# Will this change to a Trainium2 kernel pass its check?

The kernel runs 3 model parts in a row (sdxl, openelm, qwen317) on the 8 cores of one Trainium2 chip. It is written with Tile and Bass and kept as a source tree under src/, which a build step joins into one file. The check builds it, runs it in the instruction-level simulator with the race detector on, and compares the outputs with a reference. The source before the change passes.

## The change

~~~diff
--- a/src/common/stream.py
+++ b/src/common/stream.py
@@ -6,8 +6,6 @@
 def in_columns(tensor, part, source, n=2):
     width = source.shape[-1] // n
     return [(tensor, part[..., width * i:width * i + width], source[..., width * i:width * i + width]) for i in range(n)]
-def by_row(tensor, part, source):
-    return [(tensor, part[:, :, j], source[:, :, j]) for j in range(source.shape[2])]
 class Stream:
     def __init__(self, k, loads):
         self.k, self.loads, self.i = k, loads, 0
--- a/src/openelm/ffn.py
+++ b/src/openelm/ffn.py
@@ -3,7 +3,7 @@
 from src.common.kernel import Act
 from src.common.matmul import gated, partial_sums
 from src.common.order import section
-from src.common.warm import paced, warm
+from src.common.warm import warm
 from src.openelm.config import KT, ROWS, SENT, TOKENS
 from src.qwen317 import rows as intake
 def up(s, banks):
@@ -36,8 +36,7 @@
     with section(k, "openelm_ffn") as s:
         s.act.eng.preload_act_table(Act.Silu)
         intake.start(s)
-        warm(s, 3, "e_ffn")
-        paced(s, 5, "e_ffn")
+        warm(s, 1, "e_ffn")
         s.dve.did(s.dve.eng.memset(t["e_hid"][64:128, len(ROWS) - 1, :], 0.0))
         banks = Banks(s, "e_ffn")
         ready = up(s, banks)
--- a/src/qwen317/config.py
+++ b/src/qwen317/config.py
@@ -1,5 +1,6 @@
 EPS = 1e-6
 KT = 16
+ORDER = [8 * a + 4 * g + j for a in range(2) for j in range(4) for g in range(2)]
 HALF = 384
 HIDDEN = 6
 
--- a/src/qwen317/ffn.py
+++ b/src/qwen317/ffn.py
@@ -6,18 +6,18 @@
 from src.common.order import section
 from src.common.outputs import store
 from src.common.warm import paced, warm
-from src.qwen317.config import HALF, HIDDEN, KT
+from src.qwen317.config import HALF, HIDDEN, ORDER
 def gains(s):
     t = s.k.t
     src = t["q_hR"][:].rearrange("p r (j q n) -> p j q r n", j=4, q=3)
-    out = []
-    for i in range(16):
+    out = {}
+    for n, i in enumerate(ORDER):
         q, j = i // 4, i % 4
         dst, g = t["q_hT"][:, i, :].rearrange("p (r n) -> p r n", r=8), vec(s.k, "qwen317_g_m", 4 * j + q)
-        if i % 2:
-            out.append((s.act, s.act.did(s.act.eng.activation(dst, src[:, j, q % 3], Act.Copy, scale=g))))
+        if n % 2:
+            out[i] = s.act, s.act.did(s.act.eng.activation(dst, src[:, j, q % 3], Act.Copy, scale=g))
         else:
-            out.append((s.dve, s.dve.did(s.dve.eng.tensor_scalar(out=dst, in0=src[:, j, q % 3], scalar1=g, scalar2=None, op0=Alu.mult))))
+            out[i] = s.dve, s.dve.did(s.dve.eng.tensor_scalar(out=dst, in0=src[:, j, q % 3], scalar1=g, scalar2=None, op0=Alu.mult))
     return out
 def up(s, ready):
     k, t, pe, dve = s.k, s.k.t, s.pe, s.dve
@@ -25,10 +25,10 @@
     banks = t.banks("q_ffn", "gated")
     def products(a):
         cols = slice(HALF * a, HALF * a + HALF)
-        for i in range(KT):
+        for i in ORDER:
             pe.wait(*ready[i])
             for ps, w in zip(banks[2 * a:2 * a + 2], ("q_wg", "q_wu")):
-                inst = pe.eng.matmul(ps[:, 0:HALF], t["q_hT"][:, i, :], t[f"{w}{i // 8}"][:, i % 8, cols], start=i == 0, stop=i == KT - 1)
+                inst = pe.eng.matmul(ps[:, 0:HALF], t["q_hT"][:, i, :], t[f"{w}{4 * (i // 8) + i % 4}"][:, i % 8 // 4, cols], start=i == ORDER[0], stop=i == ORDER[-1])
         counts.append(pe.did(inst))
     def hidden(a):
         cols = slice(HALF * a, HALF * a + HALF)
@@ -66,14 +66,14 @@
     t = k.t
     with section(k, "qwen_ffn") as s:
         s.act.eng.preload_act_table(Act.Silu)
-        s.early(s.act, t["q_hT"][:, 1, 0:1], t["q_sil"][:, 0, 0:1])
-        s.early(s.dve, t["q_hT"][:, 0, 0:1], t["q_hn"][:, 0:1])
+        s.early(s.act, t["q_hT"][:, ORDER[1], 0:1], t["q_sil"][:, 0, 0:1])
+        s.early(s.dve, t["q_hT"][:, ORDER[0], 0:1], t["q_hn"][:, 0:1])
         s.seal(s.act, s.dve)
         warm(s, 5, "q_ffn")
         paced(s, 7, "q_ffn")
-        s.touch(t.bank("q_ffn", "spare"), "q_wg0", "q_wu0", "q_wg1")
+        s.touch(t.bank("q_ffn", "spare"), *(f"q_wg{i}" for i in range(8)), "q_wu0", "q_wu1")
         down(s, *up(s, gains(s)))
-        s.finished(s.pe, t["q_hT"], t["q_wg0"], t["q_wg1"], t["q_wu0"], t["q_wu1"], t["q_hn"], t["q_hid"], t["q_wdn0"], t["q_wdn1"], t["ident"])
+        s.finished(s.pe, t["q_hT"], *(t[f"q_w{n}{i}"] for n in "gu" for i in range(8)), t["q_hn"], t["q_hid"], t["q_wdn0"], t["q_wdn1"], t["ident"])
         others = k.pair[0], k.pair[2], k.pair[3]
         s.finished(s.act, t["q_hR"], t["q_hT"], t["vecs1"], t["q_sil"], t["epsc"], *others)
         s.finished(s.dve, t["q_hR"], t["q_hT"], t["vecs1"], t["q_sil"], t["q_hn"], t["q_hid"], *others)
--- a/src/qwen317/intake.py
+++ b/src/qwen317/intake.py
@@ -18,8 +18,7 @@
         v, m = rms_turn(s, ps, n, t["ste"], t.bank("q_intake", "small"), t.bank("q_intake", "turned"), EPS, "q_intake")
         out = t["q_hS"][:].rearrange("p (j q) n -> p j q n", j=4)
         dve.wait(pe, m)
-        for j in range(4):
-            n = dve.did(dve.eng.tensor_copy(out[:, j], v[:, j, 0:96].rearrange("p (q n) -> p q n", q=3)[:, :, 0:16]))
+        n = dve.did(dve.eng.tensor_copy(out, v[:, :, 0:96].rearrange("p j (q n) -> p j q n", q=3)[:, :, :, 0:16]))
         s.ready(dve, n, t["q_hS"])
         s.ready(s.act, ffn.total(s), t["y1"])
         dve.wait(pe)
--- a/src/qwen317/loads.py
+++ b/src/qwen317/loads.py
@@ -1,12 +1,12 @@
-from src.common.stream import by_row, in_columns, runs
+from src.common.stream import in_columns, runs
 def loads(k):
     t, ins = k.t, k.ins
     out = {}
-    for i in range(2):
-        for n in ("gate", "up"):
-            w, dst = runs(ins["qwen317_w_" + n], 4, 4), t[f"q_w{n[0]}{i}"]
-            for j, load in enumerate(by_row(dst, dst[:].rearrange("p (g j) n -> p g j n", j=4), w[:, 2 * i:2 * i + 2])):
-                out[f"q_{n}{4 * i + j}"] = [load]
+    for n in ("gate", "up"):
+        w = runs(ins["qwen317_w_" + n], 4, 4)
+        for i in range(8):
+            dst = t[f"q_w{n[0]}{i}"]
+            out[f"q_{n}{i}"] = [(dst, dst[:], w[:, 2 * (i // 4):2 * (i // 4) + 2, i % 4])]
     w = ins["qwen317_w_down"].rearrange("(a p b) n -> a p b n", a=2, b=3)
     for a in range(2):
         for i, load in enumerate(in_columns(t[f"q_wdn{a}"], t[f"q_wdn{a}"][:], w[a])):
--- a/src/qwen317/plan.py
+++ b/src/qwen317/plan.py
@@ -5,8 +5,8 @@
     "q_sum": [("sums", (2, 3), ()), ("spare", (4,), ())],
 }
 REGIONS = [
-    *((f"q_wg{i}", 12288 * i, [128, 8, 768], BF16, "s_rs", "q_ffn") for i in range(2)),
-    *((f"q_wu{i}", 24576 + 12288 * i, [128, 8, 768], BF16, "e_ag", "q_ffn") for i in range(2)),
+    *((f"q_wg{i}", 3072 * i, [128, 2, 768], BF16, "s_rs", "q_ffn") for i in range(8)),
+    *((f"q_wu{i}", 24576 + 3072 * i, [128, 2, 768], BF16, "e_ag", "q_ffn") for i in range(8)),
     *((f"q_wdn{a}", 105472 + 12288 * a, [128, 3, 2048], BF16, "e_rs", "q_ffn") for a in range(2)),
     ("pickQ", 211136, [128, 64], F32, "s_ffn", "q_sum"),
     ("q_hR", 147456, [128, 8, 192], BF16, "q_ag", "q_ffn"),
--- a/src/schedule.py
+++ b/src/schedule.py
@@ -32,12 +32,12 @@
             send_next()
             with section(k, "sums") as s:
                 consts.make_sums(s)
-        stream.go("gate0", sent=["opS0a", "opS0b", "opS0c", "opS1a", "opS1b", "ckvS"])
+        stream.go("gate0", "gate1", sent=["opS0a", "opS0b", "opS0c", "opS1a", "opS1b", "ckvS"])
         cross_kv.halves(k)
         with cross.exchange(k) as exchange:
             rows.first(k)
             exchange.rows()
-            stream.go("gate1", "up0", got=["h2Ra", "h2Rb"], behind=True)
+            stream.go("up0", got=["h2Ra", "h2Rb"], behind=True)
             cross.run(k)
             exchange.sums()
             stream.go("up1", sent=["coS0", "coS1"], got=["coR0", "coR1"])
@@ -47,19 +47,19 @@
             stream.go("down0", "down1", "e_qkv", "e_wo0", "e_wo1", "e_gate", sent=["h3Sa"])
             ffn.run(k)
             exchange.hidden_sums()
-            stream.go("e_wo2", "e_up", sent=["rsS0", "rsS1", "rsS2", "rsS3a", "rsS3b"])
+            stream.go("e_wo2", *q("gate", 0, 1), sent=["rsS0", "rsS1", "rsS2", "rsS3a", "rsS3b"])
             hand_over.run(k)
             exchange.keys()
-            stream.go("e_down", *q("gate", 0, 2), sent=["e_kvS"])
+            stream.go("e_up", "e_down", *q("gate", 1, 2), sent=["e_kvS"])
             e_attn.run(k)
             exchange.next_gather()
         with e_ffn.exchange(k):
-            stream.go(*q("gate", 2, 8), *q("up", 0, 2), sent=["e_hSa", "e_hSb"])
+            stream.go(*q("gate", 2, 8), *q("up", 0, 1), sent=["e_hSa", "e_hSb"])
             e_ffn.run(k)
-        stream.go(*q("up", 2, 6), sent=["e_rsS0", "e_rsS1a", "e_rsS1b"])
+        stream.go(*q("up", 1, 3), sent=["e_rsS0", "e_rsS1a", "e_rsS1b"])
         q_intake.run(k)
         q_ffn.gather(k)
-        stream.go(*q("up", 6, 8), *q("down", 0, 4), behind=True)
+        stream.go(*q("up", 3, 8), *q("down", 0, 4), behind=True)
         q_intake.store_out(k)
         q_ffn.run(k)
         q_ffn.exchange(k)
--- a/src/sdxl/attn.py
+++ b/src/sdxl/attn.py
@@ -106,14 +106,17 @@
         put = source.take()
         warm(s, 3, "attn", "idle", cut=2)
         heads.turn(8)
+        s.pe.wait(s.act, max(put, heads.exp[9]))
+        heads.project(0, (0,), (2,))
+        heads.project(1, (0,), (0, 1))
         heads.mix(1)
         heads.turn(9)
-        s.pe.wait(s.act, max(put, heads.exp[9]))
-        heads.project(0, (0,), (2,))
+        heads.project(0, (1,))
         heads.mix(2)
-        heads.project(0, (1,))
+        heads.project(1, (1,), (0, 1))
         heads.project(0, (2,))
-        heads.project(1, (0, 1, 2))
+        heads.project(1, (2,), (0, 1))
+        heads.project(1, (0, 1, 2), (2, 3))
         warm(s, 2, "attn", "idle", cut=2)
         s.finished(s.pe, "qT", "kTo", "kTr", "qT2", "kTo2", "kTr2", "vo", "vr", "P", "PT", "ident", "mixS", "s_wo", "memT", "s_wckv")
         s.seal(s.act, s.dve)
~~~

## Review

The diff splits q_wg and q_wu into eight tiles each and shifts the loads in schedule.py and the touch and finished lists in src/qwen317/ffn.py. This look asks: where do the gate and up matmuls wait for the weights, and which tiles does touch name before the change?

~~~text
$ cat -n src/qwen317/ffn.py | sed -n '1,80p'
1	from src.common.arena import BF16
2	from src.common.consts import vec
3	from src.common.exchange import ALL, all_gather, issue, to_owners, to_rank_zero
4	from src.common.kernel import Act, Alu
5	from src.common.matmul import accumulate, gated
6	from src.common.order import section
7	from src.common.outputs import store
8	from src.common.warm import paced, warm
9	from src.qwen317.config import HALF, HIDDEN, KT
10	def gains(s):
11	    t = s.k.t
12	    src = t["q_hR"][:].rearrange("p r (j q n) -> p j q r n", j=4, q=3)
13	    out = []
14	    for i in range(16):
15	        q, j = i // 4, i % 4
16	        dst, g = t["q_hT"][:, i, :].rearrange("p (r n) -> p r n", r=8), vec(s.k, "qwen317_g_m", 4 * j + q)
17	        if i % 2:
18	            out.append((s.act, s.act.did(s.act.eng.activation(dst, src[:, j, q % 3], Act.Copy, scale=g))))
19	        else:
20	            out.append((s.dve, s.dve.did(s.dve.eng.tensor_scalar(out=dst, in0=src[:, j, q % 3], scalar1=g, scalar2=None, op0=Alu.mult))))
21	    return out
22	def up(s, ready):
23	    k, t, pe, dve = s.k, s.k.t, s.pe, s.dve
24	    counts, done = [], {}
25	    banks = t.banks("q_ffn", "gated")
26	    def products(a):
27	        cols = slice(HALF * a, HALF * a + HALF)
28	        for i in range(KT):
29	            pe.wait(*ready[i])
30	            for ps, w in zip(banks[2 * a:2 * a + 2], ("q_wg", "q_wu")):
31	                inst = pe.eng.matmul(ps[:, 0:HALF], t["q_hT"][:, i, :], t[f"{w}{i // 8}"][:, i % 8, cols], start=i == 0, stop=i == KT - 1)
32	        counts.append(pe.did(inst))
33	    def hidden(a):
34	        cols = slice(HALF * a, HALF * a + HALF)
35	        gate, up_ = ((None, ps[:, 0:HALF], counts[a]) for ps in banks[2 * a:2 * a + 2])
36	        n = gated(s, None, gate, up_, t["q_sil"][:, a, :], 0, t["q_hn"][:, cols], Act.Silu)
37	        pe.wait(dve, n)
38	        if a:
39	            s.ready(dve, n, k.pair[1])
40	        ps = t.bank("q_ffn", "turned", a).bitcast(BF16)[:, 0:HALF].rearrange("p (b n) -> p b n", b=3)
41	        for b in range(3):
42	            inst = pe.eng.transpose(ps[:, b, :], t["q_hn"][:, HALF * a + b:HALF * a + HALF:3], t["ident"][:, :])
43	        n = dve.take(pe, pe.did(inst), t["q_hid"][:, 3 * a:3 * a + 3, :], ps)
44	        done.update({3 * a + b: (dve, n) for b in range(3)})
45	    products(0)
46	    products(1)
47	    s.touch(t.bank("q_ffn", "spare"), "q_wdn0")
48	    hidden(0)
49	    return done, lambda: hidden(1)
50	def down(s, ready, second):
51	    t, half = s.k.t, HIDDEN // 2
52	    banks = [t.bank("q_ffn", "down", n) for n in range(4)]
53	    part = lambda n, steps, **ends: accumulate(s, banks[n], lambda i: t["q_hid"][:, i, :], lambda i: t[f"q_wdn{i // half}"][:, i % half, 512 * n:512 * n + 512],
54	                                               steps, ready=ready, **ends)
55	    part(0, range(half), last=False)
56	    second()
57	    for n in range(1, 4):
58	        part(n, range(half), last=False)
59	    for n in range(4):
60	        lane, out = (s.dve, s.act)[n % 2], t[f"q_rsS{n}"]
61	        s.ready(lane, lane.take(s.pe, part(n, range(half, HIDDEN), first=False), out[:], banks[n]), out)
62	def gather(k):
63	    t = k.t
64	    all_gather(k, [(t["q_hR"][:], t["q_hS"][:].rearrange("p a n -> p (a n)"))], 4, output=(t["y1R"], t["y1"]))
65	def run(k):
66	    t = k.t
67	    with section(k, "qwen_ffn") as s:
68	        s.act.eng.preload_act_table(Act.Silu)
69	        s.early(s.act, t["q_hT"][:, 1, 0:1], t["q_sil"][:, 0, 0:1])
70	        s.early(s.dve, t["q_hT"][:, 0, 0:1], t["q_hn"][:, 0:1])
71	        s.seal(s.act, s.dve)
72	        warm(s, 5, "q_ffn")
73	        paced(s, 7, "q_ffn")
74	        s.touch(t.bank("q_ffn", "spare"), "q_wg0", "q_wu0", "q_wg1")
75	        down(s, *up(s, gains(s)))
76	        s.finished(s.pe, t["q_hT"], t["q_wg0"], t["q_wg1"], t["q_wu0"], t["q_wu1"], t["q_hn"], t["q_hid"], t["q_wdn0"], t["q_wdn1"], t["ident"])
77	        others = k.pair[0], k.pair[2], k.pair[3]
78	        s.finished(s.act, t["q_hR"], t["q_hT"], t["vecs1"], t["q_sil"], t["epsc"], *others)
79	        s.finished(s.dve, t["q_hR"], t["q_hT"], t["vecs1"], t["q_sil"], t["q_hn"], t["q_hid"], *others)
80	def exchange(k):
~~~

The gate and up matmuls of line 31 follow pe.wait(*ready[i]) on gains; old line 74 touches q_wg0, q_wu0 and q_wg1, and the new list leaves out q_wu2 to q_wu7. From the import of section on line 6, this look asks: what do touch, early, seal and finished do in src/common/order.py?

~~~text
$ cat -n src/common/order.py | sed -n '1,80p'
1	from contextlib import contextmanager
2	from concourse import mybir
3	class Lane:
4	    def __init__(self, name, eng, sem):
5	        self.name, self.eng, self.sem = name, eng, sem
6	        self.start()
7	    def start(self):
8	        self.n, self.seen = 0, {}
9	    def did(self, inst):
10	        inst.then_inc(self.sem, 1)
11	        self.n += 1
12	        return self.n
13	    def wait(self, lane, n=None):
14	        n = lane.n if n is None else n
15	        if self.seen.get(lane.name, 0) < n:
16	            self.eng.wait_ge(lane.sem, n)
17	            self.seen[lane.name] = n
18	    def copy(self, out, src, scale=None):
19	        if self.name == "act":
20	            return self.did(self.eng.copy(out, src) if scale is None else self.eng.activation(out, src, mybir.ActivationFunctionType.Copy, scale=scale))
21	        if scale is None:
22	            return self.did(self.eng.tensor_copy(out, src))
23	        return self.did(self.eng.tensor_scalar(out=out, in0=src, scalar1=scale, scalar2=None, op0=mybir.AluOpType.mult))
24	    def take(self, pe, n, out, src, scale=None):
25	        self.wait(pe, n)
26	        return self.copy(out, src, scale)
27	class Section:
28	    def __init__(self, k, done):
29	        self.k, self.done, self.last, self.sealed = k, done, [], []
30	        self.pe, self.act, self.dve, self.pool = (k.lanes[n] for n in ("pe", "act", "dve", "pool"))
31	        for lane in k.lanes.values():
32	            lane.start()
33	    def ready(self, lane, n, *tensors):
34	        self.done.setdefault((lane.sem, n), []).extend(t[:] for t in tensors)
35	    def finished(self, lane, *tensors):
36	        self.last.append((lane, [self.k.t[t] if isinstance(t, str) else t for t in tensors]))
37	    def early(self, lane, *parts):
38	        for part in parts:
39	            if lane.name == "act":
40	                lane.did(lane.eng.copy(part, self.k.t["epsc"][0:part.shape[0], 0:1]))
41	            else:
42	                lane.did(lane.eng.memset(part, 0.0))
43	        lane.wait(lane)
44	    def touch(self, bank, *tensors):
45	        for t in tensors:
46	            col = self.k.t[t][:, 0, 0:1]
47	            self.pe.eng.matmul(bank[0:1, 0:1], col, col, start=True, stop=True)
48	    def seal(self, *lanes):
49	        self.sealed += lanes
50	    def close(self):
51	        for lane in self.sealed:
52	            mark = self.k.t["seal_" + lane.name]
53	            lane.did(lane.eng.copy(mark[:], self.k.t["epsc"][0:1, 0:1]) if lane.name == "act" else lane.eng.memset(mark[:], 0.0))
54	            self.finished(lane, mark)
55	        for lane, tensors in self.last:
56	            self.ready(lane, lane.n, *tensors)
57	@contextmanager
58	def section(k, name):
59	    done = {}
60	    with k.tc.tile_critical(name=name, done=done):
61	        s = Section(k, done)
62	        yield s
63	        s.close()
~~~

The diff groups stream.go calls differently and drops by_row from src/common/stream.py. This look asks: how does Stream.go issue each load, on which queue, and how do sent, got and behind order it?

~~~text
$ cat -n src/common/stream.py | sed -n '1,60p'
1	RING = 6
2	def tiles(w, p=128):
3	    return w.rearrange("(k p) n -> p k n", p=p)
4	def runs(w, groups, tiles):
5	    return w.rearrange("(g p j) n -> p g j n", g=groups, j=tiles)
6	def in_columns(tensor, part, source, n=2):
7	    width = source.shape[-1] // n
8	    return [(tensor, part[..., width * i:width * i + width], source[..., width * i:width * i + width]) for i in range(n)]
9	def by_row(tensor, part, source):
10	    return [(tensor, part[:, :, j], source[:, :, j]) for j in range(source.shape[2])]
11	class Stream:
12	    def __init__(self, k, loads):
13	        self.k, self.loads, self.i = k, loads, 0
14	        self.sems = [k.tc.alloc_semaphore(f"stream{i}") for i in range(RING)]
15	    def issue(self, done, steps):
16	        sp, counts = self.k.sp, [0] * RING
17	        for step in steps:
18	            for tensor, part, source in self.loads[step]:
19	                r = self.i % RING
20	                if counts[r]:
21	                    sp.wait_ge(self.sems[r], counts[r])
22	                sp.dma_start(out=part, in_=source).then_inc(self.sems[r], 16)
23	                counts[r] += 16
24	                done.setdefault((self.sems[r], counts[r]), []).append(tensor[:])
25	                self.i += 1
26	    def go(self, *steps, sent=(), got=(), behind=False):
27	        got = (*got, *["mark"] * behind)
28	        k, done = self.k, {}
29	        with k.tc.tile_critical(name="stream_" + steps[0], done=done):
30	            for name in sent:
31	                k.sp.clobber_nop([k.sp.lower_ap(k.t[name][:])])
32	            for name in got:
33	                k.sp.keepalive_nop([k.sp.lower_ap(k.t[name][:])])
34	            self.issue(done, steps)
35	            next(iter(done.values())).extend(k.t[name][:] for name in (*sent, *got))
~~~

touch issues one matmul per tile on column 0, finished registers one final count for each tile, and Stream.issue waits on a ring of six semaphores with counts starting at 0 per go. Following tile_critical on line 60 of order.py: where is it defined in the library?

~~~text
$ grep -rnE 'tile_critical|def clobber_nop|def keepalive_nop|critical.*(wait|sem)' lib/concourse
(library or docs, not printed)
~~~

The diff keeps stages s_rs, e_ag and q_ffn on q_wg and q_wu while it moves loads in src/schedule.py. This look asks: which REGIONS entries of src/ have SBUF offsets below 49152, and over which stages do they live?

~~~text
$ grep -rnE '^ +\*?\(*f?"[A-Za-z0-9_{}]+", ([0-9]{1,5}|[0-9]+ [+*] [^,]*), \[' src
src/sdxl/plan.py:14:    ("s_wq", 0, [128, 10, 320], BF16, "setup", "s_self"),
src/sdxl/plan.py:15:    ("s_wk", 6400, [128, 10, 320], BF16, "setup", "s_self"),
src/sdxl/plan.py:16:    ("s_wv", 12800, [128, 10, 320], BF16, "setup", "s_self"),
src/sdxl/plan.py:17:    ("s_wckv", 19200, [128, 2, 16, 160], BF16, "setup", "s_self"),
src/sdxl/plan.py:18:    ("s_wo", 29440, [128, 3, 1280], BF16, "setup", "s_self"),
src/sdxl/plan.py:19:    *((f"opS0{c}", 47360 + 1024 * i, [128, n], BF16, "s_self", "s_mix") for i, (c, n) in enumerate(zip("abc", (512, 512, 256)))),
src/sdxl/plan.py:20:    *((f"opS1{c}", 49920 + 1280 * i, [128, 640], BF16, "s_self", "s_mix") for i, c in enumerate("ab")),
src/sdxl/plan.py:21:    ("s_wcq", 60160, [128, 10, 640], BF16, "setup", "s_rows"),
src/sdxl/plan.py:22:    ("s_wco", 72960, [128, 5, 1280], BF16, "setup", "s_rows"),
src/sdxl/plan.py:23:    ("s_wg", 0, [128, 10, 640], BF16, "s_mix", "s_ffn"),
src/sdxl/plan.py:24:    ("s_wu", 12800, [128, 10, 640], BF16, "s_mix", "s_ffn"),
src/sdxl/plan.py:29:    ("norm4", 25600, [128, 4, 640], BF16, "s_rows", "s_rows"),
src/sdxl/plan.py:31:    *((f"opR{m}", 37120 + 2560 * m, [128, 1280], BF16, "s_self", "s_oproj") for m in range(2)),
src/sdxl/plan.py:37:    *((f"x{j}", 156672 + 2560 * j, [128, 1280], BF16, "setup", "s_self") for j in range(2)),
src/sdxl/plan.py:38:    *((f"xn{j}", 161792 + 2560 * j, [128, 1280], BF16, "s_self", "s_self") for j in range(2)),
src/sdxl/plan.py:48:    ("mixS", 52480, [128, 3, 256], BF16, "setup", "s_self"),
src/sdxl/plan.py:53:    ("ckT", 92160 + 1280, [128, 5, 128], BF16, "s_rows", "s_rows"),
src/sdxl/plan.py:54:    ("c_xn", 94720, [128, 640], BF16, "s_rows", "s_rows"),
src/sdxl/plan.py:55:    *((f"{n}H", 90880 + 1280 * i, [128, 640], BF16, "s_oproj", "s_rows") for i, n in enumerate(("ck", "cv"))),
src/sdxl/plan.py:56:    *((f"h2{x}a", 85760 + 1280 * i, [128, 2, 3, 64], BF16, "s_rows", "s_rows") for i, x in enumerate("SR")),
src/sdxl/plan.py:57:    *((f"h2{x}b", 86528 + 1280 * i, [128, 2, 2, 64], BF16, "s_rows", "s_rows") for i, x in enumerate("SR")),
src/sdxl/plan.py:58:    *((f"co{x}{b}", 88320 + 640 * (2 * i + b), [128, 320], BF16, "s_rows", "s_rows") for i, x in enumerate("SR") for b in range(2)),
src/sdxl/plan.py:59:    ("cqT", 96000, [128, 10, 64], BF16, "s_rows", "s_rows"),
src/sdxl/plan.py:60:    ("cmT", 97280, [128, 10, 64], BF16, "s_rows", "s_rows"),
src/sdxl/plan.py:61:    ("cP", 98560, [128, 10, 128], BF16, "s_rows", "s_rows"),
src/sdxl/plan.py:68:    *((f"rsS{m}", 194560 + 2560 * m, [128, 1280], BF16, "s_ffn", "s_rs") for m in range(3)),
src/sdxl/plan.py:69:    *((f"rsS3{c}", 202240 + 1280 * i, [128, 640], BF16, "s_ffn", "s_rs") for i, c in enumerate("ab")),
src/qwen317/plan.py:8:    *((f"q_wg{i}", 12288 * i, [128, 8, 768], BF16, "s_rs", "q_ffn") for i in range(2)),
src/qwen317/plan.py:9:    *((f"q_wu{i}", 24576 + 12288 * i, [128, 8, 768], BF16, "e_ag", "q_ffn") for i in range(2)),
src/qwen317/plan.py:10:    *((f"q_wdn{a}", 105472 + 12288 * a, [128, 3, 2048], BF16, "e_rs", "q_ffn") for a in range(2)),
src/qwen317/plan.py:14:    ("y2R", 53248, [64, 8, 512], BF16, "q_ffn", "end"),
src/qwen317/plan.py:20:    *((f"q_rsS{n}", 194560 + 1024 * n, [128, 512], BF16, "q_ffn", "q_rs") for n in range(4)),
src/common/consts.py:26:    ("turnXf", 54272, [128, 128], F32, "setup", "s_self"),
src/common/consts.py:27:    ("turnX", 54784, [128, 128], BF16, "setup", "s_oproj"),
src/openelm/plan.py:10:    ("e_wq", 25600, [128, 12, 768], BF16, "s_ag", "e_in"),
src/openelm/plan.py:11:    ("e_wkv", 44032, [128, 2, 12, 192], BF16, "s_ag", "e_in"),
src/openelm/plan.py:12:    ("e_wo", 53248, [128, 6, 1536], BF16, "s_ag", "e_attn"),
src/openelm/plan.py:13:    ("e_wg", 71680, [128, 12, 448], BF16, "s_ag", "e_ffn"),
src/openelm/plan.py:14:    ("e_wu", 82432, [128, 12, 448], BF16, "s_rs", "e_ffn"),
src/openelm/plan.py:15:    ("e_wdn", 93184, [128, 4, 1536], BF16, "s_ag", "e_ffn"),
(42 lines in all)
~~~

The grep listed tile_critical at tile_rust.pyi:849; plan.py places q_wg at 0 to 24576, where s_wg and s_wu end at s_ffn, and q_wu from 24576, where e_wq and e_wkv end at e_in. The diff regroups loads in src/schedule.py: which sections stand before and after each regrouped go?

~~~text
$ cat -n src/schedule.py | sed -n '1,76p'
1	from src.common import consts, setup
2	from src.common.order import section
3	from src.common.stream import Stream
4	from src.openelm import attn as e_attn, ffn as e_ffn, hand_over, loads as e_loads, plan as e_plan, tables
5	from src.qwen317 import ffn as q_ffn, intake as q_intake, loads as q_loads, plan as q_plan
6	from src.sdxl import attn, cross, cross_kv, ffn, loads as s_loads, plan as s_plan, qkv, rows
7	STEPS = ["setup", "s_self", "s_ckv", "s_mix", "s_oproj", "s_cq", "s_rows", "s_ag", "s_ffn", "s_rs", "e_in", "e_kv", "e_attn", "e_ag", "e_ffn", "e_rs",
8	         "q_in", "q_ag", "q_ffn", "q_rs", "q_sum", "end"]
9	def plan(k):
10	    for table in (consts.REGIONS, s_plan.REGIONS, e_plan.REGIONS, q_plan.REGIONS):
11	        k.t.place_all(table)
12	    for table in (s_plan.BANKS, e_plan.BANKS, q_plan.BANKS):
13	        k.t.plan_banks(table)
14	    return Stream(k, s_loads.loads(k) | e_loads.loads(k) | q_loads.loads(k))
15	def q(what, a, b):
16	    return [f"q_{what}{i}" for i in range(a, b)]
17	def run(k):
18	    stream = plan(k)
19	    with k.tc.manual_schedule():
20	        setup.load_first(k)
21	        stream.go("x", "qkv")
22	        with section(k, "constants") as s:
23	            consts.make(s)
24	        stream.go("ckv", "wo")
25	        setup.load_rows(k)
26	        stream.go("wcq", "wco")
27	        qkv.run(k)
28	        qkv.exchange(k)
29	        with attn.exchange(k) as send_next:
30	            setup.load(k)
31	            attn.run(k)
32	            send_next()
33	            with section(k, "sums") as s:
34	                consts.make_sums(s)
35	        stream.go("gate0", sent=["opS0a", "opS0b", "opS0c", "opS1a", "opS1b", "ckvS"])
36	        cross_kv.halves(k)
37	        with cross.exchange(k) as exchange:
38	            rows.first(k)
39	            exchange.rows()
40	            stream.go("gate1", "up0", got=["h2Ra", "h2Rb"], behind=True)
41	            cross.run(k)
42	            exchange.sums()
43	            stream.go("up1", sent=["coS0", "coS1"], got=["coR0", "coR1"])
44	            rows.last(k)
45	            exchange.gather()
46	            setup.burst(k, "small_tables", k.pool, tables.small_loads(k))
47	            stream.go("down0", "down1", "e_qkv", "e_wo0", "e_wo1", "e_gate", sent=["h3Sa"])
48	            ffn.run(k)
49	            exchange.hidden_sums()
50	            stream.go("e_wo2", "e_up", sent=["rsS0", "rsS1", "rsS2", "rsS3a", "rsS3b"])
51	            hand_over.run(k)
52	            exchange.keys()
53	            stream.go("e_down", *q("gate", 0, 2), sent=["e_kvS"])
54	            e_attn.run(k)
55	            exchange.next_gather()
56	        with e_ffn.exchange(k):
57	            stream.go(*q("gate", 2, 8), *q("up", 0, 2), sent=["e_hSa", "e_hSb"])
58	            e_ffn.run(k)
59	        stream.go(*q("up", 2, 6), sent=["e_rsS0", "e_rsS1a", "e_rsS1b"])
60	        q_intake.run(k)
61	        q_ffn.gather(k)
62	        stream.go(*q("up", 6, 8), *q("down", 0, 4), behind=True)
63	        q_intake.store_out(k)
64	        q_ffn.run(k)
65	        q_ffn.exchange(k)
66	        q_ffn.store_out(k)
~~~

This look reads tile_critical at tile_rust.pyi:849 and asks: where do engines wait for outside writers of a tile used in a body?

~~~text
$ cat -n lib/concourse/tile_rust.pyi | sed -n '845,924p'
(library or docs, not printed)
~~~

The stub at tile_rust.pyi:849 gives the signature and does not show the waits. schedule.py now brings q_gate0 at line 50, after ffn.run on line 48, and q_up3 to q_up7 before q_ffn.run on line 64. This look asks: which pages of docs describe waits into a tile_critical body with done?

~~~text
$ grep -rnE critical docs
(library or docs, not printed)
~~~

The schedule of line 31 runs attn.run, whose output projection the diff reorders around heads.mix(1) and turn(9). This look asks: which PSUM banks, semaphore counts and steps do project, mix and turn use, and where do the bank readers wait?

~~~text
$ cat -n src/sdxl/attn.py | sed -n '18,97p'
18	    def scores(self, u):
19	        s, t = self.s, self.s.k.t
20	        hd, j = u // 2, u % 2
21	        i, rows, cols = hd // 2, slice(64 * (hd % 2), 64 * (hd % 2) + 64), slice(128 * j, 128 * j + 128)
22	        q, *keys = (t[x][:] for x in ("qT2", "kTo2", "kTr2")) if hd == 4 else (t[x][rows, i, :] for x in ("qT", "kTo", "kTr"))
23	        ps, (nmax, tot, _) = t.bank("attn", "scores", u % 2), self.cols(u)
24	        if u > 1:
25	            s.pe.wait(s.act, self.exp[u - 2])
26	        for half in range(2):
27	            inst = s.pe.eng.matmul(ps[:, 256 * half:256 * half + 256], q[:, cols], keys[half], start=True, stop=True)
28	        n = minus_max(s, s.pe.did(inst), ps, nmax)
29	        if u >= 4:
30	            s.act.wait(s.pe, self.turned[u - 4])
31	        self.exp[u] = exponentials(s, n, [ps], [t["P"][:, u % 4, :]], nmax, tot)
32	    def normalize(self, u):
33	        _, tot, inv = self.cols(u)
34	        self.norm[u] = divide(self.s, self.exp[u], [self.s.k.t["P"][:, u % 4, :]], tot, inv)
35	    def turn(self, u):
36	        s, t, hd, j = self.s, self.s.k.t, u // 2, u % 2
37	        pt = t.bank("attn", "turned", hd % 2).bitcast(BF16).rearrange("p (k n) -> p k n", k=4)
38	        s.pe.wait(s.dve, self.norm[u])
39	        if hd >= 2:
40	            s.pe.wait(*self.put[hd - 2])
41	        for kt in range(4):
42	            inst = s.pe.eng.transpose(pt[:, kt, 128 * j:128 * j + 128], t["P"][:, u % 4, 128 * kt:128 * kt + 128], t["ident"][:, :])
43	        self.turned[u] = s.pe.did(inst)
44	        if hd == 4:
45	            lane, cols = (s.act, s.dve)[j], slice(128 * j, 128 * j + 128)
46	            n = lane.take(s.pe, self.turned[u], t["PT"][:, 2, :, cols], pt[:, :, cols])
47	            if j:
48	                self.put[hd] = lane, n
49	            else:
50	                s.pe.wait(lane, n)
51	        elif j:
52	            lane = s.dve if hd % 2 else s.act
53	            if hd >= 2:
54	                lane.wait(s.pe, self.mixed)
55	            self.put[hd] = lane, lane.take(s.pe, self.turned[u], t["PT"][:, hd % 2], pt)
56	    def mix(self, i):
57	        s, t, m = self.s, self.s.k.t, SLOTS[i]
58	        heads = range(2 * i, 2 * i + m // 64)
59	        for hd in heads:
60	            s.pe.wait(*self.put[hd])
61	        if i:
62	            s.pe.wait(s.act, self.mixes[i - 1])
63	        mp = t.bank("attn", "mixed", i)[:, 0:256]
64	        for kt in range(4):
65	            v = (t["vo"], t["vr"])[kt // 2][:, kt % 2, :]
66	            for hd in heads:
67	                p = 64 * (hd % 2)
68	                inst = s.pe.eng.matmul(mp[p:p + 64, :], v[:, 64 * hd:64 * hd + 64], t["PT"][:, (0, 1, 0, 1, 2)[hd], kt, :], start=kt == 0, stop=kt == 3)
69	        self.mixed = s.pe.did(inst)
70	        order = lambda ap, axes: ap.rearrange(f"p ({axes}) -> p r m t", r=8, m=2)
71	        self.mixes[i] = s.act.take(s.pe, self.mixed, order(t["mixS"][0:m, i, :], "m r t"), order(mp[0:m, :], "r m t"))
72	    def project(self, m, slots, only=range(4)):
73	        s, t = self.s, self.s.k.t
74	        for n, (ps, (name, at, a, width)) in enumerate(zip(t.banks("attn", f"out{m}"), CHUNKS[m])):
75	            if n not in only:
76	                continue
77	            for i in slots:
78	                s.pe.wait(s.act, self.mixes[i])
79	                inst = s.pe.eng.matmul(ps[:, 0:width], t["mixS"][:, i, 128 * m:128 * m + 128], t["s_wo"][:, i, a:a + width], start=i == 0, stop=i == 2)
80	            if slots[-1] == 2:
81	                lane = (s.dve, s.act)[(n + m) % 2]
82	                s.ready(lane, lane.take(s.pe, s.pe.did(inst), t[name][:, at:at + width], ps[:, 0:width]), t[name])
83	def run(k):
84	    t = k.t
85	    with section(k, "attn") as s:
86	        s.early(s.act, t["st2"][:, 1:2], t["P"][:, 0, 0:1])
87	        s.early(s.dve, t["st2"][:, 0:1])
88	        make_pairs(s)
89	        heads, source = Heads(s), cross_kv.Products(s)
90	        heads.scores(0)
91	        heads.scores(1)
92	        warm(s, 7, "attn", cut=4)
93	        heads.normalize(0)
94	        for u in range(2, 10):
95	            heads.scores(u)
96	            if u < 4:
97	                warm(s, 1 + u % 2, "attn")
~~~

The docs grep pointed to 02-tile.md:118-155 for critical sections. attn.py:74-79 starts a group in each out bank at slot 0, and turn(9) writes the turned bank for hd 4. This look asks: which bank numbers do the BANKS tables give attn out0, out1, scores, turned, mixed and idle, and the e_ffn and q_ffn groups?

~~~text
$ grep -rnE '^ +"[a-z_0-9]+": \[|\("[a-z0-9_]+", \([0-9, ]+\), |^CHUNKS|^SLOTS|Products|chunks|CHUNKS' src
src/sdxl/cross_kv.py:14:class Products:
src/sdxl/config.py:4:SLOTS = (128, 128, 64)
src/sdxl/attn.py:9:CHUNKS = ((("opS0a", 0, 0, 512), ("opS0b", 0, 512, 512), ("opS0c", 0, 1024, 256)),
src/sdxl/attn.py:74:        for n, (ps, (name, at, a, width)) in enumerate(zip(t.banks("attn", f"out{m}"), CHUNKS[m])):
src/sdxl/attn.py:89:        heads, source = Heads(s), cross_kv.Products(s)
src/sdxl/plan.py:3:    "ln1": [("turned", (0, 1, 2), ()), ("vectors", (7,), ()), ("spare", (6,), ())],
src/sdxl/plan.py:4:    "qkv": [("spare", (6,), ()), ("k", (4, 5), ()), ("v", (7, 0), ()), ("q", (1, 2), ()), ("last", (3,), ()), ("mem", (4, 5), ("k",))],
src/sdxl/plan.py:5:    "attn": [("scores", (0, 1), ()), ("turned", (2, 3), ()), ("mixed", (4, 4, 4), ()), ("spare", (7,), ()), ("product", (6,), ()),
src/sdxl/plan.py:6:             ("out0", (5, 7, 6), ("product", "spare")), ("out1", (0, 1, 3, 2), ("scores", "turned")), ("idle", (4,), ("mixed",))],
src/sdxl/plan.py:7:    "rows": [("sums", (0, 1), ()), ("spread", (2, 3, 4, 5), ()), ("small", (2,), ("spread",)),
src/sdxl/plan.py:8:             ("keys_turned", (7,), ()), ("turned", (3, 2, 7), ("spread", "small", "keys_turned")), ("next", (4, 5), ("spread",)), ("spare", (6,), ())],
src/sdxl/plan.py:9:    "cross": [("next", (4, 5), ()), ("queries", (6, 7, 6, 7), ()), ("scores", (0, 1, 2, 3), ()), ("spare", (7,), ("queries",)),
src/sdxl/plan.py:10:              ("turned", (0, 1, 2, 3), ("scores",)), ("mixed", (6, 7, 6, 7), ("queries", "spare")), ("theirs", (2, 3), ("turned",))],
src/sdxl/plan.py:11:    "ffn": [("spare", (7,), ()), ("vectors", (6,), ()), ("ring", tuple(range(8)), ("spare", "vectors"))],
src/qwen317/plan.py:3:    "q_intake": [("sums", (0,), ()), ("small", (3,), ()), ("turned", (4,), ()), ("spare", (5,), ())],
src/qwen317/plan.py:4:    "q_ffn": [("gated", (0, 1, 2, 3), ()), ("turned", (4, 5), ()), ("spare", (7,), ()), ("down", (6, 7, 0, 1), ("gated", "spare"))],
src/qwen317/plan.py:5:    "q_sum": [("sums", (2, 3), ()), ("spare", (4,), ())],
src/openelm/plan.py:3:    "e_in": [("picked", (0,), ()), ("small", (1,), ()), ("turned", (2,), ()), ("spare", (3,), ()), ("products", (4, 5), ()), ("sums", (6, 7), ()),
src/openelm/plan.py:4:             ("kv_turned", (1,), ("small",)), ("q_turned", (2,), ("turned",))],
src/openelm/plan.py:5:    "e_attn": [("scores", (0, 1, 2), ()), ("spare", (5,), ()), ("turned", (3, 4, 5), ("spare",)), ("values", (6,), ()), ("sums", (7,), ()),
src/openelm/plan.py:6:               ("mixed", (6, 0, 3), ("values", "scores", "turned")), ("small", (1,), ("scores",)), ("rows_turned", (2,), ("scores",))],
src/openelm/plan.py:7:    "e_ffn": [("picked", (7,), ()), ("spare", (6,), ()), ("ring", tuple(range(7)), ("spare",))],
~~~

~~~text
$ cat -n docs/trainium-docs/programming-models/02-tile.md | sed -n '116,180p'
(library or docs, not printed)
~~~

02-tile.md shows that an instruction of a body with done waits for earlier work on its tensors, so q_wu2 to q_wu7 need no touch. plan.py:5-6 puts out1 chunks 0 and 1 on banks 0 and 1, turned on 2 and 3. The diff deletes by_row and splits tiles: who else names by_row, paced, q_wg or q_wu?

~~~text
$ grep -rnE 'by_row|paced|q_w[gu]|import .*ORDER|def rms_turn|s_wo"|"mark"|return v|heads\.(mix|turn|project|normalize)' src
src/sdxl/attn.py:79:                inst = s.pe.eng.matmul(ps[:, 0:width], t["mixS"][:, i, 128 * m:128 * m + 128], t["s_wo"][:, i, a:a + width], start=i == 0, stop=i == 2)
src/sdxl/attn.py:93:        heads.normalize(0)
src/sdxl/attn.py:100:                heads.project(0, (0,), (u - 8,))
src/sdxl/attn.py:101:            heads.normalize(u - 1)
src/sdxl/attn.py:102:            heads.turn(u - 2)
src/sdxl/attn.py:104:                heads.mix(0)
src/sdxl/attn.py:105:        heads.normalize(9)
src/sdxl/attn.py:108:        heads.turn(8)
src/sdxl/attn.py:109:        heads.mix(1)
src/sdxl/attn.py:110:        heads.turn(9)
src/sdxl/attn.py:112:        heads.project(0, (0,), (2,))
src/sdxl/attn.py:113:        heads.mix(2)
src/sdxl/attn.py:114:        heads.project(0, (1,))
src/sdxl/attn.py:115:        heads.project(0, (2,))
src/sdxl/attn.py:116:        heads.project(1, (0, 1, 2))
src/sdxl/attn.py:118:        s.finished(s.pe, "qT", "kTo", "kTr", "qT2", "kTo2", "kTr2", "vo", "vr", "P", "PT", "ident", "mixS", "s_wo", "memT", "s_wckv")
src/sdxl/plan.py:18:    ("s_wo", 29440, [128, 3, 1280], BF16, "setup", "s_self"),
src/sdxl/ffn.py:9:from src.common.warm import paced, warm
src/sdxl/ffn.py:52:        paced(s, 7, "ffn")
src/sdxl/loads.py:11:    wo, dst = ins["sdxl_w_o"], t["s_wo"]
src/qwen317/plan.py:8:    *((f"q_wg{i}", 12288 * i, [128, 8, 768], BF16, "s_rs", "q_ffn") for i in range(2)),
src/qwen317/plan.py:9:    *((f"q_wu{i}", 24576 + 12288 * i, [128, 8, 768], BF16, "e_ag", "q_ffn") for i in range(2)),
src/qwen317/ffn.py:8:from src.common.warm import paced, warm
src/qwen317/ffn.py:30:            for ps, w in zip(banks[2 * a:2 * a + 2], ("q_wg", "q_wu")):
src/qwen317/ffn.py:73:        paced(s, 7, "q_ffn")
src/qwen317/ffn.py:74:        s.touch(t.bank("q_ffn", "spare"), "q_wg0", "q_wu0", "q_wg1")
src/qwen317/ffn.py:76:        s.finished(s.pe, t["q_hT"], t["q_wg0"], t["q_wg1"], t["q_wu0"], t["q_wu1"], t["q_hn"], t["q_hid"], t["q_wdn0"], t["q_wdn1"], t["ident"])
src/qwen317/ffn.py:96:        paced(s, 7, "q_sum")
src/qwen317/loads.py:1:from src.common.stream import by_row, in_columns, runs
src/qwen317/loads.py:8:            for j, load in enumerate(by_row(dst, dst[:].rearrange("p (g j) n -> p g j n", j=4), w[:, 2 * i:2 * i + 2])):
src/common/quarter.py:12:def rms_turn(s, ps, n, st, small, bank, eps, stage):
src/common/quarter.py:32:    return v, pe.did(inst)
src/common/warm.py:10:def paced(s, n, stage, use="spare"):
src/common/stream.py:9:def by_row(tensor, part, source):
src/common/stream.py:27:        got = (*got, *["mark"] * behind)
src/common/consts.py:23:    ("mark", 139392, [1, 192], BF16, "setup", "end"),
src/common/consts.py:48:    for part in (t["s_wo"][64:128, 2, :], t["mixS"][64:128, 2, :], t["rows7"][:]):
src/common/consts.py:51:    s.finished(dve, "identf", "ident", "epsc", "s_wo", "mixS", "rows7")
src/common/exchange.py:16:    with section(k, "mark") as s:
src/common/exchange.py:18:            s.pool.wait(s.pool, s.pool.did(s.pool.eng.memset(k.t["mark"][:], 0.0)))
(43 lines in all)
~~~

The grep shows by_row named in stream.py and qwen317/loads.py only, both changed by the diff, and the literal names q_wg and q_wu only in plan.py and ffn.py of qwen317. The printed lines did not show the body of paced or the shape of v in rms_turn; both stay open with low weight. What does the check say of the changed kernel?

## Verdict

1. The change splits q_wg and q_wu into eight tiles each, reorders the Qwen products, moves loads, advances projections in attn, merges the intake copies and drops warm work in e_ffn. 2. Memory: eight tiles of 2*768*2 = 3072 bytes fill the old 24576. s_wg and s_wu end at s_ffn, before s_rs; e_wq and e_wkv end at e_in, before e_ag (plan.py files, schedule.py:7-8). 3. Lost wait: old ffn.py:74 touched three tiles; q_wu2 to q_wu7 are untouched now. Tile gives each instruction of a done body its wait, and stream.py:24 lists each load, so the matmuls wait. 4. Values: chunk 8a+4g+j reads tile 4a+j, row g, as loaded. ORDER runs from 0 to 15 for start and stop. Early writes to chunks 0 and 4 stay on the lanes that later write them. 5. Banks, the heaviest risk: out1 chunks 0 and 1 take banks 0 and 1 of scores; the wait on exp[9] now precedes them. Chunks 2 and 3 take banks 3 and 2 of turned, still after mix(2), which waits for put[4] (attn.py:59-60). Slots stay in order 0, 1, 2 per bank. 6. Queues: the moved loads wait for work traced earlier, so no cycle appears. 7. Open: the body of paced and the shape of v in the intake copy were not read; both likely hold. The kernel likely passes.

Forecast: passes.

## The check

~~~text
tile_stack_sdxl_openelm_qwen317.py: 42 modules, 1944 lines
Relative error of output 0 in the simulator: 4.930e-03
Relative error of output 1 in the simulator: 6.193e-03
Relative error of output 2 in the simulator: 7.274e-03
1 passed
~~~

## What the pass rests on

The check passed. In attn.py:45-50, turn(8) makes the tensor engine wait for a scalar-engine copy that is likely counted after exp[9], so that wait may guard banks 0 and 1 as well. Which scores, products and takes stand before turn(8) in the changed file?

~~~text
$ cat -n src/sdxl/attn.py | sed -n '88,124p'
88	        make_pairs(s)
89	        heads, source = Heads(s), cross_kv.Products(s)
90	        heads.scores(0)
91	        heads.scores(1)
92	        warm(s, 7, "attn", cut=4)
93	        heads.normalize(0)
94	        for u in range(2, 10):
95	            heads.scores(u)
96	            if u < 4:
97	                warm(s, 1 + u % 2, "attn")
98	            source.go((0, 0, 0, 3, 3, 3, 2, 3, 2, 0)[u])
99	            if u > 7:
100	                heads.project(0, (0,), (u - 8,))
101	            heads.normalize(u - 1)
102	            heads.turn(u - 2)
103	            if u == 6:
104	                heads.mix(0)
105	        heads.normalize(9)
106	        put = source.take()
107	        warm(s, 3, "attn", "idle", cut=2)
108	        heads.turn(8)
109	        s.pe.wait(s.act, max(put, heads.exp[9]))
110	        heads.project(0, (0,), (2,))
111	        heads.project(1, (0,), (0, 1))
112	        heads.mix(1)
113	        heads.turn(9)
114	        heads.project(0, (1,))
115	        heads.mix(2)
116	        heads.project(1, (1,), (0, 1))
117	        heads.project(0, (2,))
118	        heads.project(1, (2,), (0, 1))
119	        heads.project(1, (0, 1, 2), (2, 3))
120	        warm(s, 2, "attn", "idle", cut=2)
121	        s.finished(s.pe, "qT", "kTo", "kTr", "qT2", "kTo2", "kTr2", "vo", "vr", "P", "PT", "ident", "mixS", "s_wo", "memT", "s_wckv")
122	        s.seal(s.act, s.dve)
123	        s.finished(s.act, "P", "PT", "mixS", "st2", "epsc", *k.pair)
124	        s.finished(s.dve, "P", "PT", "st2", *k.pair)
~~~

The pass leaves open what source.take counts. The name Products in attn.py:89 leads to src/sdxl/cross_kv.py:14, so this look asks: which bank does Products fill, and which lane and count does take return?

~~~text
$ cat -n src/sdxl/cross_kv.py | sed -n '12,45p'
12	        inst = s.pe.eng.transpose(ps[:, i, :], t["mem"][:, first:128 * RUN * (g + 1):RUN], t["ident"][:, :])
13	    s.act.take(s.pe, s.pe.did(inst), t["memT"][:, n * half:n * half + n, :], ps)
14	class Products:
15	    def __init__(self, s):
16	        self.s, self.i = s, 0
17	        self.ps = s.k.t.bank("attn", "product")[:, 0:2 * CKV]
18	    def go(self, n):
19	        s, t = self.s, self.s.k.t
20	        for kk in range(self.i, min(self.i + n, KT_MEM)):
21	            inst = s.pe.eng.matmul(self.ps.rearrange("p (a n) -> p a n", a=2), t["memT"][:, kk, :], t["s_wckv"][:, :, kk, :], start=kk == 0, stop=kk == KT_MEM - 1)
22	            if kk == KT_MEM - 1:
23	                self.made = s.pe.did(inst)
24	        self.i += n
25	    def take(self):
26	        n = self.s.act.take(self.s.pe, self.made, self.s.k.t["ckvS"][:, :], self.ps)
27	        self.s.ready(self.s.act, n, self.s.k.t["ckvS"])
28	        return n
29	def sends(k):
30	    t = k.t
31	    return [(t["ckvR"][:], t["ckvS"][:], "repeat", "R p f -> S p R f", {})], [t["ckvR"][:]]
32	def halves(k):
33	    t = k.t
34	    with section(k, "halves") as s:
35	        for i, n in enumerate(("ckH", "cvH")):
36	            src = t["ckvR"][:].rearrange("p (h r) (a f) -> p h a r f", h=2, a=2)[:, bass.ds(k.pool_pid() % 2, 1), i].squeeze(1)
37	            s.ready(s.pool, s.pool.did(s.pool.eng.tensor_copy(t[n][:].rearrange("p (r f) -> p r f", r=4), src)), t[n])
38	        s.finished(s.pool, "ckvR")
~~~

The lines show that turn(8) and take both make the wait on exp[9] redundant, because put and the turn(8) copy are counted later on the same lane. What matters is that chunk 2 of out1, bank 3 of turned, is held back past put[3]. How does the check answer if chunk 2 starts with chunks 0 and 1?

In src/sdxl/attn.py the early projection takes chunks 0 and 1, banks 0 and 1. Chunk 2 uses bank 3, which turn(7) filled for head 3 and which the DVE copy put[3] reads. The tensor engine first waits for put[3] in mix(1); norm[8], on which turn(8) waits, is traced before that copy. Starting slot 0 of chunk 2 ahead of mix(1) lets a matmul write bank 3 while the copy may still read it. The race detector should name this pair.

~~~diff
--- a/src/sdxl/attn.py
+++ b/src/sdxl/attn.py
@@ -108,7 +108,7 @@
         heads.turn(8)
         s.pe.wait(s.act, max(put, heads.exp[9]))
         heads.project(0, (0,), (2,))
-        heads.project(1, (0,), (0, 1))
+        heads.project(1, (0,), (0, 1, 2))
         heads.mix(1)
         heads.turn(9)
         heads.project(0, (1,))
@@ -116,7 +116,8 @@
         heads.project(1, (1,), (0, 1))
         heads.project(0, (2,))
         heads.project(1, (2,), (0, 1))
-        heads.project(1, (0, 1, 2), (2, 3))
+        heads.project(1, (1, 2), (2,))
+        heads.project(1, (0, 1, 2), (3,))
         warm(s, 2, "attn", "idle", cut=2)
         s.finished(s.pe, "qT", "kTo", "kTr", "qT2", "kTo2", "kTr2", "vo", "vr", "P", "PT", "ident", "mixS", "s_wo", "memT", "s_wckv")
         s.seal(s.act, s.dve)
~~~

Data race: the race detector should report a RaceCondition on PSUM bank 3 between the vector engine's copy of the turned head 3 and the tensor engine's projection matmul.

~~~text
tile_stack_sdxl_openelm_qwen317.py: 42 modules, 1945 lines
E   concourse.bass_interp.WorkerRaceCondition: Worker process crashed during simulation: 1 (exit code 1), 2 (exit code 1), 3 (exit code 1), 4 (exit code 1), 5 (exit code 1), 6 (exit code 1), 7 (exit code 1), 8 (exit code 1)
E   Worker 1 raised bass_rust.PsumBankConflict: PSUM bank conflict (core 0): PE WRITE(pair1) and the earlier DVE READ(pair1) both use PSUM bank 3, partitions 0-31, and nothing orders them: the earlier instruction is DVE instruction #62 and engine PE is only synchronized with DVE instructions through #61. Two engines may not access one 2048-byte PSUM bank within the same 32-partition quadrant at the same time, reads included and whether or not their bytes overlap (here partitions 0-127 on DVE and 0-127 on PE): the bank is one single-ported RAM per partition and the hardware does not arbitrate. On trn2 the NEFF runs to completion and NRT reports TRAINIUM_NC_ERROR_TYPE_PSUM_COLLISION (NRT_EXEC_COMPLETED_WITH_ERR, code 1004), a colliding read can return corrupted data and a colliding Activation or DVE write is mostly dropped; measured for every pairing of a PE write, an Activation read or write and a DVE read or write in one block, clean across quadrants and across banks. Order the two with a semaphore wait, or put them on different banks. (neuron-cc's scheduler fences such pairs, in a p
E   Prior Instruction I-3125 : DVE TensorCopy wait:S[lane_pe]>=36 out=[dt.bfloat16@timed_kernel/PT_160_set+1024:[[3072, 128], [1, 1024]]] in=[dt.bfloat16@pair1_set+1024:[[2048, 128], [1, 1024]]]  update:S[lane_dve]++1 layer=timed_kernel
E   Current Instruction I-3150 :  PE Matmult out=[dt.float32@pair1_set+512:[[1024, 128], [1, 512]]] in=[dt.bfloat16@timed_kernel/s_wo_119_set+640:[[3840, 128], [1, 512]], dt.bfloat16@timed_kernel/mixS_161_set+128:[[768, 128], [1, 128]]] start_tensor_calc=True stop_tensor_calc=False tile_size=(128, 128) tile_position=(0, 0)  layer=timed_kernel
E   Prior READ AP: PhysicalAccessPattern(ap=[[2048, 128], [1, 1024]], offset=1024, dtype=dt.bfloat16, dynamic_ap_info=None, memref='pair1', memsetref='pair1_set', shape_register=None, bass_ap=None)
E   Current WRITE AP: PhysicalAccessPattern(ap=[[1024, 128], [1, 512]], offset=512, dtype=dt.float32, dynamic_ap_info=None, memref='pair1', memsetref='pair1_set', shape_register=None, bass_ap=None)
E   Prior Instruction Traceback:
E     File "test_sim_stack_sdxl_openelm_qwen317.py", line 1161, in test_tile_stack_sdxl_openelm_qwen317
E       _rtest()
E     File "test_sim_stack_sdxl_openelm_qwen317.py", line 867, in test_tile_stack_sdxl_openelm_qwen317
E       _ret = tile_stack_sdxl_openelm_qwen317_kernel(tc, ins, outs)
E     File "src/main.py:14, in tile_stack_sdxl_openelm_qwen317_kernel
E       schedule__run(common_kernel__Kernel(tc, ins, outs, schedule__STEPS))
E     File "src/schedule.py:31, in schedule__run
E       sdxl_attn__run(k)
E     File "src/sdxl/attn.py:102, in sdxl_attn__run
E       heads.turn(u - 2)
E     File "src/sdxl/attn.py:55, in turn
E       self.put[hd] = lane, lane.take(s.pe, self.turned[u], t["PT"][:, hd % 2], pt)
E     File "src/common/order.py:26, in take
E       return self.copy(out, src, scale)
E     File "src/common/order.py:22, in copy
E       return self.did(self.eng.tensor_copy(out, src))
E   Current Instruction Traceback:
E     File "test_sim_stack_sdxl_openelm_qwen317.py", line 1161, in test_tile_stack_sdxl_openelm_qwen317
E       _rtest()
E     File "test_sim_stack_sdxl_openelm_qwen317.py", line 867, in test_tile_stack_sdxl_openelm_qwen317
E       _ret = tile_stack_sdxl_openelm_qwen317_kernel(tc, ins, outs)
E     File "src/main.py:14, in tile_stack_sdxl_openelm_qwen317_kernel
E       schedule__run(common_kernel__Kernel(tc, ins, outs, schedule__STEPS))
E     File "src/schedule.py:31, in schedule__run
E       sdxl_attn__run(k)
E     File "src/sdxl/attn.py:111, in sdxl_attn__run
E       heads.project(1, (0,), (0, 1, 2))
E     File "src/sdxl/attn.py:79, in project
E       inst = s.pe.eng.matmul(ps[:, 0:width], t["mixS"][:, i, 128 * m:128 * m + 128], t["s_wo"][:, i, a:a + width], start=i == 0, stop=i == 2)
E   (The other workers' errors are in this exception's `raised`, and on stderr.)
1 failed
~~~

## Why

In src/sdxl/attn.py the changed kernel starts out1 chunks 0 and 1 early, on PSUM banks 0 and 1. Chunk 2, on bank 3, starts only at line 119, after mix(1) has waited for put[3], the DVE copy of head 3 out of that bank. This version passed. With slot 0 of chunk 2 moved to line 111, ahead of mix(1), the check failed on bank 3: the copy was DVE instruction 62, and PE was synchronized only through 61. The runs do not isolate the split weight tiles, the moved loads or the wait on exp[9].

The try's forecast named a RaceCondition; worker 1 raised PsumBankConflict, for the pair it had described.

In these runs, out1 chunk 2 held when it started after mix(1)'s wait for put[3], and failed when it started before.

Read before the verdict: src/qwen317/ffn.py:1-80, src/common/order.py:1-80, src/common/stream.py:1-60, src/schedule.py:1-76, lib/concourse/tile_rust.pyi:845-924, src/sdxl/attn.py:18-97, docs/trainium-docs/programming-models/02-tile.md:116-180.
